# Will this change to a Trainium2 kernel pass its check?

The kernel runs 3 model parts in a row (tinyllama, hgrn, minicpm2) on the 8 cores of one Trainium2 chip. It is written with Tile and Bass and kept as a source tree under src/, which a build step joins into one file. The check builds it, runs it in the instruction-level simulator with the race detector on, and compares the outputs with a reference. The source before the change passes.

## The change

~~~diff
--- a/src/common/order.py
+++ b/src/common/order.py
@@ -14,6 +14,9 @@
         self.cx, self.passed = cx, {}
     def __call__(self, engine, *marks):
         for m in marks:
+            if isinstance(m, list):
+                self(engine, *m)
+                continue
             if m is None or m.section not in (None, self.cx.section):
                 continue
             key = engine.engine, m.sem.name, m.section
--- a/src/common/rows.py
+++ b/src/common/rows.py
@@ -10,6 +10,13 @@
     for h in range(2):
         out.append((lambda t, h=h: t[64 * h : 64 * h + 64, 8 * whole : 8 * whole + 4, at : at + width], rest[:, h]))
     return out
+def cut(pieces, step):
+    out = []
+    for part, src in pieces:
+        for lo in range(0, src.shape[1], step):
+            mid = slice(lo, min(lo + step, src.shape[1]))
+            out.append((lambda t, part=part, mid=mid: part(t)[:, mid], src[:, mid]))
+    return out
 def join_halves(cx, every, col, n, *after):
     v = every.rearrange("p (c h) f -> p c h f", h=2)
     cx.hold(cx.nc.scalar, *after)
--- a/src/common/stream.py
+++ b/src/common/stream.py
@@ -1,7 +1,7 @@
 from src.common.order import Mark
 class Load:
-    def __init__(self, name, shape, pieces):
-        self.name, self.shape, self.pieces = name, shape, pieces
+    def __init__(self, name, shape, pieces, calm=False):
+        self.name, self.shape, self.pieces, self.calm = name, shape, pieces, calm
         self.after, self.freed, self.mark, self.tile = [], None, None, None
     def bytes(self):
         n = 2
@@ -20,7 +20,8 @@
         self.cx, self.queue = cx, [x for x in loads if not isinstance(x, Pad)]
         self.loads = {x.name: x for x in loads if isinstance(x, Load)}
         self.sems = [cx.tc.alloc_semaphore(f"stream{k}") for k in range(self.SEMS)]
-        self.counts, self.sent = [0] * self.SEMS, 0
+        self.calm_sems = [cx.tc.alloc_semaphore(f"calm{k}") for k in range(2)]
+        self.counts, self.sent = {}, 0
         size = cx.arena.end["ring"] - cx.arena.start["ring"]
         head, live = 0, []
         for x in loads:
@@ -49,17 +50,24 @@
             if not x.pieces:
                 x.mark = [m for y in x.after for m in y.freed]
                 continue
-            k = self.sent % self.SEMS
-            self.sent += 1
-            if self.counts[k]:
-                cx.hold(nc.sync, Mark(self.sems[k], self.counts[k]))
             for y in x.after:
                 cx.hold(nc.sync, *y.freed)
-            for part, source in x.pieces:
-                source = source(nc.sync) if callable(source) else source
-                nc.sync.dma_start(out=part(x.tile), in_=source).then_inc(self.sems[k], 16)
-                self.counts[k] += 16
-            x.mark = Mark(self.sems[k], self.counts[k])
+            if x.calm:
+                for n, piece in enumerate(x.pieces):
+                    x.mark = [x.mark[-1] if n else None, self._send(x, [piece], self.calm_sems[n % 2])]
+            else:
+                self.sent += 1
+                x.mark = self._send(x, x.pieces, self.sems[self.sent % self.SEMS])
+    def _send(self, x, pieces, sem):
+        sp, count = self.cx.nc.sync, self.counts.get(sem.name, 0)
+        if count:
+            self.cx.hold(sp, Mark(sem, count))
+        for part, source in pieces:
+            source = source(sp) if callable(source) else source
+            sp.dma_start(out=part(x.tile), in_=source).then_inc(sem, 16)
+            count += 16
+        self.counts[sem.name] = count
+        return Mark(sem, count)
     def _may_go(self, x):
         return x.mark() is not None if isinstance(x, Gate) else callable(x) or all(y.freed is not None for y in x.after)
     def get(self, name):
--- a/src/hgrn/ffn_out.py
+++ b/src/hgrn/ffn_out.py
@@ -12,9 +12,6 @@
     cx.hold(nc.vector, m, s.x1[i])
     s.y1[i] = cx.dve.tick(nc.vector.tensor_tensor(p.y1[i][:], bank.f[:, 0:OWN], p.x1[:, i, :], ALU.add))
     cx.arena.wide.give(bank, s.y1[i])
-def send_rows(cx, s, *after):
-    p, tiles = s.p, []
-    for every, own in zip([*p.y0all, *p.y1all], [*p.y0, *p.y1]):
-        tiles.append((every[:], own[:]))
-    s.rows = cx.exchange.to_first("rows", tiles, *s.y0.values(), *s.y1.values(), *after)
+def send_rows(cx, name, tiles, rows, marks, *after):
+    return cx.exchange.to_first(name, [(every[:], own[:]) for every, own in zip(tiles, rows)], *marks.values(), *after)
 
--- a/src/hgrn/weights.py
+++ b/src/hgrn/weights.py
@@ -1,5 +1,5 @@
 from src.common.order import Mark
-from src.common.rows import paired, plain
+from src.common.rows import cut, paired, plain
 from src.common.stream import Load
 from src.common.types import ALU
 from src.hgrn.config import D, FF, HALF, OWN
@@ -11,7 +11,7 @@
         Load("yu_half", [128, 12, 2 * HALF], []),
         Load("yuf", [128, 12, 3 * OWN], yuf),
         Load("h_wgu", [128, 12, 2 * FF], paired(ins["w_mgate"], 0, FF, OWN) + paired(ins["w_mup"], FF, FF, OWN)),
-        Load("h_wd", [128, 4, D], plain(ins["w_mdown"])),
+        Load("h_wd", [128, 4, D], cut(plain(ins["w_mdown"]), 1), calm=True),
     ]
 def vectors(ins):
     return [("h_" + n, ins[n]) for n in ("g_a", "b_u", "b_f", "g_m")]
--- a/src/minicpm2/weights.py
+++ b/src/minicpm2/weights.py
@@ -1,5 +1,5 @@
 from src.common.order import Mark
-from src.common.rows import paired, plain
+from src.common.rows import cut, paired, plain
 from src.common.stream import Load
 from src.common.types import ALU
 from src.minicpm2.config import BLOCKS, E, FF, FF_BLOCKS, FF_ROWS, GROUPS, N, OWN, QKV
@@ -8,13 +8,15 @@
     qkv = []
     for n, lo, w in (("w_q", 0, OWN), ("w_k", OWN, E), ("w_v", OWN + E, E)):
         qkv += paired(ins[n], lo, w, OWN)
+    calm = lambda name, shape, pieces, step: Load(name, shape, cut(pieces, step), calm=True)
+    down = [(lambda t: t[:].rearrange("p (c j) n -> p c (j n)", j=FF_BLOCKS), ins["w_down"].rearrange("(c p j) n -> p c (j n)", p=FF_ROWS, j=FF_BLOCKS))]
     return [
-        Load("k3", [128, N, BLOCKS * E], cache("k_past")),
-        Load("wqkv3", [128, 12, QKV], qkv),
-        Load("v3", [128, N, BLOCKS * E], cache("v_past")),
-        Load("wo3", [64, 8 * GROUPS, OWN], plain(ins["w_o"], p=64)),
-        Load("wgu3", [128, 12, 2 * FF], paired(ins["w_gate"], 0, FF, OWN) + paired(ins["w_up"], FF, FF, OWN)),
-        Load("wd3", [FF_ROWS, 32, OWN], [(lambda t: t[:].rearrange("p (c j) n -> p c (j n)", j=FF_BLOCKS), ins["w_down"].rearrange("(c p j) n -> p c (j n)", p=FF_ROWS, j=FF_BLOCKS))]),
+        calm("k3", [128, N, BLOCKS * E], cache("k_past"), 3),
+        calm("wqkv3", [128, 12, QKV], qkv, 8),
+        calm("v3", [128, N, BLOCKS * E], cache("v_past"), 3),
+        calm("wo3", [64, 8 * GROUPS, OWN], plain(ins["w_o"], p=64), 12),
+        calm("wgu3", [128, 12, 2 * FF], paired(ins["w_gate"], 0, FF, OWN) + paired(ins["w_up"], FF, FF, OWN), 2),
+        calm("wd3", [FF_ROWS, 32, OWN], down, 2),
     ]
 def vectors(ins):
     return [("m_" + n, ins[n]) for n in ("g_a", "g_m")]
--- a/src/schedule.py
+++ b/src/schedule.py
@@ -21,10 +21,16 @@
             recurrence_feed_forward(cx, h)
         with cx.critical("decode_attention"):
             decode_attention(cx, h, m)
-        store_prompt(cx, h)
+        store_y0(cx, h)
         tc.no_sync_barrier()
-        with cx.critical("decode_feed_forward"):
-            decode_feed_forward(cx, m)
+        with cx.critical("decode_hidden"):
+            decode_hidden(cx, h, m)
+        store_y1(cx, h)
+        tc.no_sync_barrier()
+        with cx.critical("decode_last"):
+            m_ffn.ffn_out(cx, m)
+            cx.exchange.finish()
+            arrived(cx, [m.p.y2all], [m.y2all])
         cx.nc.sync.dma_start(out=outs[2][:, :], in_=m.p.y2all[:].rearrange("p c n -> p (c n)"))
 def states(cx):
     t, h, m = SimpleNamespace(), SimpleNamespace(), SimpleNamespace()
@@ -126,6 +132,7 @@
     m_entry.entry(cx, m)
     m.seen["x"] = m.xall
     m_project.clear_queries(cx, m)
+    y0_here = h_out.send_rows(cx, "y0r", h.p.y0all, h.p.y0, h.y0)
     run(keys)
     m_warm.warm_up(cx, m, 6)
     m_project.project(cx, m)
@@ -134,25 +141,25 @@
     m_warm.warm_up(cx, m, 10)
     m_values.values(cx, m)
     m_warm.warm_up(cx, m, 16)
-    h_out.send_rows(cx, h, m.mixall)
+    arrived(cx, h.p.y0all, [y0_here, m.mixall])
+def decode_hidden(cx, h, m):
     m_output.output(cx, m)
+    y1_here = h_out.send_rows(cx, "y1r", h.p.y1all, h.p.y1, h.y1, m.mixall)
     m_warm.warm_up(cx, m, 14)
-    arrived(cx, [*h.p.y0all, *h.p.y1all], [h.rows, m.x1all])
-def decode_feed_forward(cx, m):
     m_ffn.ffn_in(cx, m)
     m_warm.warm_up(cx, m, 12)
-    m_ffn.ffn_out(cx, m)
-    cx.exchange.finish()
-    arrived(cx, [m.p.y2all], [m.y2all])
+    arrived(cx, h.p.y1all, [y1_here, m.hall])
 def arrived(cx, tiles, marks):
     sp = cx.nc.sync
     cx.hold(sp, *marks)
     sp.clobber_nop([sp.lower_ap(t[:]) for t in tiles])
-def store_prompt(cx, h):
-    sp, (y0, y1, _) = cx.nc.sync, cx.outs
+def store_y0(cx, h):
+    sp, out = cx.nc.sync, cx.outs[0]
     for i in range(3):
-        rows = slice(128 * i, 128 * i + 128)
-        sp.dma_start(out=y0[rows, 0:NEXT_D].rearrange("t (c n) -> t c n", c=8), in_=h.p.y0all[i][:, :, 0:NEXT])
-        sp.dma_start(out=y0[rows, NEXT_D:].rearrange("t (c n) -> t c n", c=8), in_=h.p.y0all[i][:, :, NEXT:])
-        sp.dma_start(out=y1[rows, :], in_=h.p.y1all[i][:].rearrange("p c n -> p (c n)"))
+        rows = out[128 * i : 128 * i + 128, :]
+        sp.dma_start(out=rows[:, 0:NEXT_D].rearrange("t (c n) -> t c n", c=8), in_=h.p.y0all[i][:, :, 0:NEXT])
+        sp.dma_start(out=rows[:, NEXT_D:].rearrange("t (c n) -> t c n", c=8), in_=h.p.y0all[i][:, :, NEXT:])
+def store_y1(cx, h):
+    for i in range(3):
+        cx.nc.sync.dma_start(out=cx.outs[1][128 * i : 128 * i + 128, :], in_=h.p.y1all[i][:].rearrange("p c n -> p (c n)"))
 
~~~

## Review

The change splits weight loads, the row exchange and the prompt stores; a mark from another section is skipped without a wait. In schedule.py, where are the section borders, and what lies between them before the change?

~~~text
$ cat -n src/schedule.py | sed -n '1,80p'
1	from types import SimpleNamespace
2	from src.common.consts import Consts
3	from src.common.context import Context
4	from src.common.order import pause, run, step, weave
5	from src.common.pipes import warm
6	from src.common.stream import Gate, Stream
7	from src.common.vectors import Vectors, own_rows
8	from src.hgrn import ffn_in as h_in, ffn_out as h_out, gates as h_gates, output as h_output, plan as h_plan, weights as h_weights
9	from src.minicpm2 import cache as m_cache, entry as m_entry, ffn as m_ffn, output as m_output, plan as m_plan, project as m_project, scores as m_scores, values as m_values, warm as m_warm, weights as m_weights
10	from src.tinyllama.config import NEXT, NEXT_D
11	from src.tinyllama import attend as t_attend, entry as t_entry, ffn_in as t_in, ffn_out as t_out, output as t_output, plan as t_plan, project as t_project, weights as t_weights
12	def build(tc, ins, outs):
13	    cx = Context(tc, ins, outs)
14	    with cx.stack:
15	        t, h, m = states(cx)
16	        with cx.critical("prompt"):
17	            prompt(cx, t, h, m)
18	        with cx.critical("recurrence"):
19	            recurrence(cx, t, h)
20	        with cx.critical("recurrence_feed_forward"):
21	            recurrence_feed_forward(cx, h)
22	        with cx.critical("decode_attention"):
23	            decode_attention(cx, h, m)
24	        store_prompt(cx, h)
25	        tc.no_sync_barrier()
26	        with cx.critical("decode_feed_forward"):
27	            decode_feed_forward(cx, m)
28	        cx.nc.sync.dma_start(out=outs[2][:, :], in_=m.p.y2all[:].rearrange("p c n -> p (c n)"))
29	def states(cx):
30	    t, h, m = SimpleNamespace(), SimpleNamespace(), SimpleNamespace()
31	    ti, hi, mi = cx.inputs("tinyllama"), cx.inputs("hgrn"), cx.inputs("minicpm2")
32	    cx.consts = Consts(cx)
33	    names, pieces = own_rows(h_weights.vectors(hi) + m_weights.vectors(mi))
34	    t.vectors = h.vectors = m.vectors = Vectors(cx, "late", names, pieces, cx.nc.gpsimd)
35	    t.own = Vectors(cx, "own_g", ["g", "g+"], t_weights.own_pieces(cx, ti), cx.nc.gpsimd)
36	    t.gains = Vectors(cx, "gains", range(16), t_weights.gain_pieces(ti), cx.nc.scalar, step=4)
37	    gate = lambda d, i: Gate(lambda: d.get(i))
38	    tl, hl, ml = t_weights.loads(cx, ti), h_weights.loads(hi), m_weights.loads(mi)
39	    t.x1all, t.y0T, h.mixed, h.x1all, h.parts, m.seen = {}, {}, {}, {}, {}, {}
40	    rotary = lambda: t_weights.rotary(cx, t.p)
41	    t.mixed = {}
42	    order = [*tl[:6], rotary, *tl[6:-3], gate(t.x1all, 1), *tl[-3:], *hl[:-1], gate(h.x1all, 0), hl[-1], *ml[:4], gate(m.seen, "x"), *ml[4:]]
43	    cx.stream = Stream(cx, order)
44	    t.p = t_plan.plan(cx)
45	    h.p = h_plan.plan(cx, t.p)
46	    m.p = m_plan.plan(cx, h.p)
47	    for s, names in ((t, "r hT projected turned v qkT p_read pT_read attended mixT x1 x1_turned hid parts down y0"), (h, "prepared s x1 x1_turned hid y1")):
48	        for n in names.split():
49	            setattr(s, n, {})
50	    t.glu_done, t.next = None, h.p
51	    h.y0T, h.y0, h.trailed, h.done, h.gate_free = t.y0T, t.y0, [None, None], [None, None], [None, None]
52	    m.keys = {}
53	    return t, h, m
54	def prompt(cx, t, h, m):
55	    three = range(3)
56	    t.vectors.clear()
57	    cx.stream.advance()
58	    cx.consts.identity(t.gains.load)
59	    cx.consts.masks()
60	    cx.exchange.open()
61	    t.gains.turn()
62	    for i in three:
63	        t_entry.entry(cx, t, i)
64	    t_weights.shape_rotary(cx, t.p)
65	    t.own.load()
66	    t_weights.own_columns(cx, t.p)
67	    t.vectors.load(t.vectors.cleared)
68	    h_weights.bias(cx, h.p)
69	    m_weights.rotary(cx, m.p)
70	    projects, attends, outputs, x1s, ins, outs, t.ends = ([f(cx, t, i) for i in three] for f in (t_project.project, t_attend.attend, t_output.output, t_output.finish, t_in.ffn_in, t_out.ffn_out, t_out.finish))
71	    warm(cx, 8, t.p.hT[0][:, 0:4, :].rearrange("p k t -> p (k t)"), *t.hT[0])
72	    step(*projects[:2])
73	    run(projects[0])
74	    step(projects[2])
75	    run(projects[1])
76	    weave(attends[0], projects[2])
77	    step(attends[1], attends[1])
78	    run(outputs[0], attends[1])
79	    t.vectors.turn()
80	    t.own.turn()
~~~

Sections prompt, recurrence, recurrence_feed_forward, decode_attention and decode_feed_forward were shown, with store_prompt and a barrier before the last. What stands in decode_attention and the rest of schedule.py that the change rearranges?

~~~text
$ cat -n src/schedule.py | sed -n '80,157p'
80	    t.own.turn()
81	    step(attends[2], attends[2])
82	    run(outputs[1])
83	    step(x1s[0])
84	    weave(attends[2], x1s[0])
85	    run(outputs[2])
86	    step(x1s[1])
87	    t_in.join_columns(cx, t)
88	    weave(ins[0], x1s[1], pause(5), x1s[2])
89	    run(ins[1])
90	    h_weights.forget_bias(cx, h)
91	    m_weights.shape_rotary(cx, m.p)
92	    run(ins[2])
93	    run(outs[0])
94	    weave(outs[1], pause(4), t.ends[0])
95	    weave(outs[2], pause(4), t.ends[1])
96	def recurrence(cx, t, h):
97	    three = range(3)
98	    h.glu_done, h.trail_free = t.glu_done, [t.down[2]]
99	    h_gates.join_columns(cx, h)
100	    gates, h.x1s = ([f(cx, h, i) for i in three] for f in (h_gates.gates, h_output.finish))
101	    part = cx.exchange.ends("part")
102	    weave(gates[0], pause(5), t.ends[2])
103	    run(gates[1])
104	    run(h_output.output(cx, h, 0, 0, *part))
105	    h.msg_free, h.flow_free = cx.exchange.ends("y0"), [t.y0[2]]
106	    weave(gates[2], pause(6), h.x1s[0])
107	    run(h_output.output(cx, h, 1, 1, *part))
108	def recurrence_feed_forward(cx, h):
109	    ins = [h_in.ffn_in(cx, h, i) for i in range(3)]
110	    out = lambda i, slot, *before: h_out.ffn_out(cx, h, i, slot, *cx.exchange.ends(*before))
111	    weave(ins[0], h_output.output(cx, h, 2, 0, *cx.exchange.ends("s0")), pause(4), h.x1s[1])
112	    run(out(0, 1, "s1"))
113	    weave(ins[1], pause(5), h.x1s[2])
114	    run(out(1, 0, "s2"))
115	    h_out.finish(cx, h, 0)
116	    run(ins[2])
117	    run(out(2, 1, "half0"))
118	    cx.stream.free("h_wd", cx.pe.now())
119	def decode_attention(cx, h, m):
120	    keys = m_cache.turn_keys(cx, m)
121	    for _ in range(5):
122	        step(keys)
123	    h_out.finish(cx, h, 1)
124	    h_out.finish(cx, h, 2)
125	    m.y1, m.early_free, m.hidden_free = h.y1[2], [h.x1[2]], cx.pe.now()
126	    m_entry.entry(cx, m)
127	    m.seen["x"] = m.xall
128	    m_project.clear_queries(cx, m)
129	    run(keys)
130	    m_warm.warm_up(cx, m, 6)
131	    m_project.project(cx, m)
132	    m_warm.warm_up(cx, m, 4)
133	    m_scores.scores(cx, m)
134	    m_warm.warm_up(cx, m, 10)
135	    m_values.values(cx, m)
136	    m_warm.warm_up(cx, m, 16)
137	    h_out.send_rows(cx, h, m.mixall)
138	    m_output.output(cx, m)
139	    m_warm.warm_up(cx, m, 14)
140	    arrived(cx, [*h.p.y0all, *h.p.y1all], [h.rows, m.x1all])
141	def decode_feed_forward(cx, m):
142	    m_ffn.ffn_in(cx, m)
143	    m_warm.warm_up(cx, m, 12)
144	    m_ffn.ffn_out(cx, m)
145	    cx.exchange.finish()
146	    arrived(cx, [m.p.y2all], [m.y2all])
147	def arrived(cx, tiles, marks):
148	    sp = cx.nc.sync
149	    cx.hold(sp, *marks)
150	    sp.clobber_nop([sp.lower_ap(t[:]) for t in tiles])
151	def store_prompt(cx, h):
152	    sp, (y0, y1, _) = cx.nc.sync, cx.outs
153	    for i in range(3):
154	        rows = slice(128 * i, 128 * i + 128)
155	        sp.dma_start(out=y0[rows, 0:NEXT_D].rearrange("t (c n) -> t c n", c=8), in_=h.p.y0all[i][:, :, 0:NEXT])
156	        sp.dma_start(out=y0[rows, NEXT_D:].rearrange("t (c n) -> t c n", c=8), in_=h.p.y0all[i][:, :, NEXT:])
157	        sp.dma_start(out=y1[rows, :], in_=h.p.y1all[i][:].rearrange("p c n -> p (c n)"))
~~~

The old send_rows came once, after values, and one arrived in decode_attention covered y0all and y1all before store_prompt. How does context.py open a section, and what happens to semaphores and tiles at its end?

~~~text
$ cat -n src/common/context.py | sed -n '1,33p'
1	from contextlib import ExitStack, contextmanager
2	from src.common.arena import Arena
3	from src.common.exchange import Exchange
4	from src.common.order import Holds, Progress
5	class Context:
6	    def __init__(self, tc, ins, outs):
7	        self.tc, self.nc, self.ins, self.outs = tc, tc.nc, ins, outs
8	        self.stack = ExitStack()
9	        self.arena = Arena(tc.nc, self.stack)
10	        self.section, self.hold = None, Holds(self)
11	        self.pe, self.act, self.dve, self.pool = self.counters = [Progress(self, n) for n in ("pe", "act", "dve", "pool")]
12	        self.exchange = Exchange(self)
13	        self.pids = {}
14	        self.stream = self.consts = self.squared = None
15	    def pid(self, engine):
16	        if engine.engine not in self.pids:
17	            self.pids[engine.engine] = engine.partition_id()
18	        return self.pids[engine.engine]
19	    def progress(self):
20	        return [c.now() for c in self.counters]
21	    @contextmanager
22	    def critical(self, name):
23	        self.section, self.arena.touched, done = name, {}, {}
24	        for c in self.counters:
25	            c.count = 0
26	        with self.tc.tile_critical(name=name, done=done):
27	            yield
28	            for m in filter(None, self.progress()):
29	                done[m.sem, m.value] = [x.tensor[:] for x in self.arena.touched.values()]
30	    def hold_pool(self, *marks):
31	        self.hold(self.nc.gpsimd, self.pool.now(), *marks)
32	    def inputs(self, layer):
33	        return {k[len(layer) + 1 :]: v for k, v in self.ins.items() if k.startswith(layer + "_")}
~~~

Each section resets the engine counts and hands the touched tiles to Tile. How does exchange.py number, queue and mark the messages that the two new send_rows will use?

~~~text
$ cat -n src/common/exchange.py | sed -n '1,41p'
1	from concourse.replica_groups import get_cc_xor_peer_info
2	from src.common.order import Mark
3	from src.common.types import F32, I32
4	NODE = 128
5	class Exchange:
6	    ARRIVALS = 16
7	    def __init__(self, cx):
8	        self.cx, self.sent = cx, []
9	    def gather(self, name, every, mine, *after):
10	        return self._send(name, every, mine, after, repeat="R p f -> S p R f")
11	    def scatter(self, name, every, mine, *after):
12	        return self._send(name, every, mine, after, rearrange="R p (S f) -> S p R f")
13	    def _send(self, name, every, mine, after, **pattern):
14	        cx, pool = self.cx, self.cx.nc.gpsimd
15	        arrived, done = (cx.tc.alloc_semaphore(f"{name}_{end}") for end in ("in", "out"))
16	        cx.hold(pool, *after)
17	        pool.remote_dma_broadcast_einops(every.bitcast(I32), mine.bitcast(I32), remote_sem=arrived, local_sem=done, **pattern)
18	        end = Mark(done, pool.remote_dma_broadcast_local_sem_inc)
19	        self.sent.append((name, end))
20	        return Mark(arrived, self.ARRIVALS)
21	    def to_first(self, name, tiles, *after):
22	        cx, pool = self.cx, self.cx.nc.gpsimd
23	        arrived, done = (cx.tc.alloc_semaphore(f"{name}_{end}") for end in ("in", "out"))
24	        cx.hold(pool, *after)
25	        for arm in pool.switch_core_id(n=NODE):
26	            routes = [get_cc_xor_peer_info(arm.logical - arm.logical % 8 + r, r) for r in range(8)]
27	            total, mine = len(tiles) * sum(x.peer_dma_mask.bit_count() for x in routes), routes[arm.logical % 8]
28	            for every, own in tiles:
29	                pool.remote_dma(every[:, arm.logical % 8, :], own, remote_sem=arrived, local_sem=done, pid=mine.peer_pid, routing_id=mine.peer_routing_id, dma_engine_mask=mine.peer_dma_mask)
30	            pool.wait_ge(done, len(tiles) * mine.peer_dma_mask.bit_count())
31	            if arm.logical % 8:
32	                pool.sem_inc(arrived, total)
33	        return Mark(arrived, total)
34	    def open(self):
35	        cx, t = self.cx, self.cx.consts.minus_half
36	        every = cx.arena.tile("const", "hello", [128, 8, 1], F32)
37	        self.opened = self.gather("hello", every[:], t[:], cx.consts.half_ready)
38	    def ends(self, *kinds):
39	        return [end for name, end in self.sent if name.startswith(kinds)]
40	    def finish(self):
41	        self.cx.hold(self.cx.nc.gpsimd, self.opened, *self.ends(""))
~~~

to_first sends to the first core with no arrival wait of its own, and pool waits for its local end. Which tiles does arena.py count as touched, and how are addresses given?

~~~text
$ cat -n src/common/arena.py | sed -n '1,53p'
1	from src.common.types import BF16, F32, U8
2	AREAS = {
3	    "const": 7040,
4	    "ring": 121600,
5	    "early": 20128,
6	    "flow": 10368,
7	    "mix": 12288,
8	    "entry": 12416,
9	    "parts": 12288,
10	    "work": 16512,
11	}
12	class Placed:
13	    def __init__(self, arena, tensor):
14	        self.arena, self.tensor, self.name, self.shape = arena, tensor, tensor.name, tensor.shape
15	    def __getitem__(self, key):
16	        self.arena.touched[self.name] = self
17	        return self.tensor[key]
18	class Bank(Placed):
19	    f = property(lambda self: self[:])
20	    h = property(lambda self: self[:].bitcast(BF16))
21	class Ring:
22	    def __init__(self, banks):
23	        self.left = [(b, ()) for b in banks]
24	    def take(self):
25	        return self.left.pop(0)
26	    def give(self, bank, *marks):
27	        self.left.append((bank, marks))
28	class Arena:
29	    def __init__(self, nc, stack):
30	        self.nc, self.touched = nc, {}
31	        pad = -nc.sbuf_base % 32
32	        base = nc.sbuf_base + pad
33	        self.slab = stack.enter_context(nc.sbuf_tensor("arena", [128, pad + sum(AREAS.values())], U8))
34	        self.start, self.end, self.used = {}, {}, {}
35	        for name, size in AREAS.items():
36	            self.start[name], self.end[name], self.used[name] = base, base + size, base
37	            base += size
38	        self.banks = [Bank(self, stack.enter_context(nc.psum_tensor(f"bank{i}", [128, 512], F32))) for i in range(8)]
39	        self.small, self.wide = Ring(self.banks[0:2]), Ring(self.banks[2:8])
40	    def tile(self, area, name, shape, dtype=BF16, at=None):
41	        size = (4 if dtype == F32 else 2) * _product(shape[1:])
42	        offset = self.used[area] if at is None else self.start[area] + at
43	        assert offset + size <= self.end[area], f"{name}: {size} bytes at {offset - self.start[area]} of area {area}"
44	        if at is None:
45	            self.used[area] = -(-(offset + size) // 32) * 32
46	        return Placed(self, self.nc.alloc_sbuf_tensor_at(name, list(shape), dtype, offset=offset))
47	    def reuse(self, area, at=0):
48	        self.used[area] = self.start[area] + at
49	def _product(xs):
50	    n = 1
51	    for x in xs:
52	        n *= x
53	    return n
~~~

Indexing a placed tile marks it touched, and Tile gets those tensors with the final counts of the engines that pass filter(None); the arena lines gave eight areas and eight banks. Where does hgrn/plan.py place y0all, y1all, y0 and y1, and over what earlier tiles?

~~~text
$ cat -n src/hgrn/plan.py | sed -n '1,27p'
1	from types import SimpleNamespace
2	from src.common.types import F32
3	def plan(cx, before):
4	    tile, three, arena = cx.arena.tile, range(3), cx.arena
5	    p = SimpleNamespace(junk=before.junk, glu=before.glu, row=before.row, y0=before.y0)
6	    p.b_f, p.b_o = tile("const", "b_f2", [128, 2], F32), tile("const", "b_o2", [128, 192])
7	    p.cols = tile("const", "cols2", [128, 16], F32)
8	    p.y0T = [tile("entry", f"y0T{i}", [128, 8, 258], at=4128 * i) for i in three]
9	    p.mixed = [tile("parts", f"mixed2_{i}", [128, 8, 192], at=4096 * i) for i in three]
10	    p.x1all = [tile("entry", f"x1all2_{i}", [128, 8, 258], at=4128 * i) for i in three]
11	    p.parts = [tile("parts", f"parts2_{i}", [128, 8, 192], at=4096 * i) for i in three]
12	    p.y0all, p.y1all = before.mixed, p.parts
13	    p.gate = tile("work", "gate_a", [128, 3, 128], F32, at=8192), tile("work", "gate_b", [64, 3, 128], F32, at=9728)
14	    p.soft = tile("work", "soft_a", [128, 3, 128], F32, at=11264), tile("work", "soft_b", [64, 3, 128], F32, at=12800)
15	    p.hid = [tile("work", f"hid2_{i}", [128, 512], at=at) for i, at in enumerate((6144, 7168, 14336))]
16	    p.stage = [tile("work", f"stage_h{i}", [128, 8, 192], at=3072 * i) for i in range(2)]
17	    arena.reuse("early", 13312)
18	    p.trail = [tile("early", f"trail{i}", [128, 2, 128], F32) for i in range(2)]
19	    p.sm = [tile("early", f"sm{i}", [128, 256]) for i in three]
20	    p.xb = [tile("early", f"xb2_{i}", [128, 192]) for i in range(2)]
21	    arena.reuse("early", 17920)
22	    p.x1m = [tile("early", f"x1m2_{i}", [128, 258]) for i in three]
23	    arena.reuse("flow")
24	    p.x1 = tile("flow", "x1_2", [128, 3, 192], F32)
25	    p.res = tile("flow", "res2", [128, 3, 192], F32)
26	    p.y1 = [tile("flow", f"y1_{i}", [128, 192]) for i in three]
27	    return p
~~~

In hgrn/plan.py y0all is the earlier layer's mixed list, y1all is parts2 in area parts, and y0 comes from the earlier plan. Open hazards: marks skipped over the new section borders, counter semaphores reused per section, list marks, early row sends into y0all. tile_critical takes done as semaphore and value pairs. Where do the pages in docs/ tell of critical sections and done=?

~~~text
$ grep -rnE 'tile_critical|critical section|critical body|`done`|done=|clobber_nop' docs
(library or docs, not printed)
~~~

The grep pointed to 02-tile.md, with critical sections with done= at lines 135 to 180 and a rule 13 on signals that can leave ahead of some earlier work of their core. What conditions do those lines set for done, and what do they leave to the kernel?

~~~text
$ cat -n docs/trainium-docs/programming-models/02-tile.md | sed -n '133,188p'
(library or docs, not printed)
~~~

Lines 149 to 180 showed that with done= Tile holds a body's instruction back until prior work on its own operands is done, and a remote DMA until prior work on every tensor of the body is; the order inside the body, accesses that no operand shows and increments from other cores are among the things left to the kernel. Which lines of src/ touch the mixed tiles that become y0all, or place a tile in area mix?

~~~text
$ grep -rnE '\bmixed\b|"mix"|p\.y0\b|p\.y1\b|\bhere\b' src
src/minicpm2/warm.py:4:    w, here = cx.stream.get("wqkv3")
src/minicpm2/warm.py:5:    warm(cx, count, w[:, 0, 0:QKV], here)
src/minicpm2/output.py:7:    w, here = cx.stream.get("wo3")
src/minicpm2/output.py:10:    m = cx.pe.tick(chain(cx, bank.f[0:N, 0:OWN], [(x[:, k // GROUPS, N * (k % GROUPS) : N * (k % GROUPS) + N], w[:, k, :]) for k in range(8 * GROUPS)], {0: [*free, here, s.mixall]}))
src/minicpm2/values.py:6:    v, here = cx.stream.get("v3")
src/minicpm2/values.py:19:    cx.hold(nc.tensor, *free, end, here, s.v)
src/minicpm2/project.py:11:    w, here = cx.stream.get("wqkv3")
src/minicpm2/project.py:17:    m = cx.pe.tick(chain(cx, bank.f[0:N, 0:QKV], [(t, w[:, k, :]) for k, t in enumerate(operand(x))], {0: [*free, here, s.xall], 8: [joined]}))
src/minicpm2/ffn.py:10:    w, here = cx.stream.get("wgu3")
src/minicpm2/ffn.py:17:        m = cx.pe.tick(chain(cx, bank.f[0:N, 0:FF], [(t, w[:, k, FF * h : FF * h + FF]) for k, t in enumerate(operand(x))], {0: [*free, here, s.x1all], 8: [joined]}))
src/minicpm2/ffn.py:31:    w, here = cx.stream.get("wd3")
src/minicpm2/ffn.py:33:    m = cx.pe.tick(chain(cx, bank.f[0:N, 0:OWN], [(p.hall[:, k // FF_BLOCKS, N * (k % FF_BLOCKS) : N * (k % FF_BLOCKS) + N], w[:, k, :]) for k in range(8 * FF_BLOCKS)], {0: [*free, here, s.hall]}))
src/minicpm2/cache.py:8:    k, here = cx.stream.get("k3")
src/minicpm2/cache.py:11:        bank, m = turn(cx, blocks, here)
src/minicpm2/entry.py:7:    y, pick = p.y1[2], cx.consts.eye[:, FIRST : FIRST + N]
src/schedule.py:39:    t.x1all, t.y0T, h.mixed, h.x1all, h.parts, m.seen = {}, {}, {}, {}, {}, {}
src/schedule.py:41:    t.mixed = {}
src/common/arena.py:7:    "mix": 12288,
src/common/consts.py:20:        here = self.load(self.eye32, np.eye(128))
src/common/consts.py:26:        cx.hold(nc.vector, here)
src/common/consts.py:30:        here = self.load(self.mask32, np.where(t[None, :] > t[:, None], MASKED, 0.0))
src/common/consts.py:32:        cx.hold(nc.vector, here)
src/tinyllama/ffn_out.py:11:    here = [mark for _, mark in w]
src/tinyllama/ffn_out.py:13:    s.parts[i] = yield from send_partial(cx, f"part{i}", p.stage[slot], p.parts[i], groups_of(NEXT, REST), hid, rows, *here, s.hid[i], s.attended[2], *cx.exchange.ends("mix"))
src/tinyllama/ffn_out.py:21:    y = p.y0[i]
src/tinyllama/output.py:8:    w, here = cx.stream.get("wo")
src/tinyllama/output.py:10:    s.mixed[i] = yield from send_partial(cx, f"mix{i}", p.stage[i % 2], p.mixed[i], groups_of(NEXT, REST), lhs, [w[:, k, :] for k in range(2)], here, s.mixT[i], *cx.exchange.ends(f"mix{i - 2}"))
src/tinyllama/output.py:15:    bank, m = add_parts(cx, p.mixed[i], slice(0, T), s.mixed[i])
src/tinyllama/project.py:11:        w, here = cx.stream.get(n)
src/tinyllama/project.py:12:        waits[0].append(here)
src/tinyllama/plan.py:24:    p.y0 = [tile("flow", f"y0_{i}", [128, 256]) for i in three]
src/tinyllama/plan.py:27:    p.mixed = [tile("mix", f"mixed{i}", [128, 8, 256]) for i in three]
src/tinyllama/ffn_in.py:8:        w, here = cx.stream.get(n)
src/tinyllama/ffn_in.py:9:        cx.hold_pool(here, *room)
src/tinyllama/ffn_in.py:15:    w, here = cx.stream.get(("w_gate", "w_up")[b % 2])
src/tinyllama/ffn_in.py:17:    return (lambda k: w[:, k, c : c + 128]), here
src/tinyllama/ffn_in.py:27:        block, here = _block(cx, s, b)
src/tinyllama/ffn_in.py:29:        waits = [*free, here, arrived]
src/tinyllama/entry.py:7:    x, here = cx.stream.get(f"x{i}")
src/tinyllama/entry.py:12:        bank, m = turn(cx, [(lambda h, k=k: h[:, 128 * k : 128 * k + 128], x[:, c : c + 512 - STEP + 1 : STEP]) for k, c in enumerate(cols)], here)
(58 lines in all)
~~~

The grep over the mixed tiles showed that add_parts reads mixed. What does hgrn/ffn_out.py do with the h_wd mark, which becomes a list, and where is y1 written?

~~~text
$ cat -n src/hgrn/ffn_out.py | sed -n '1,19p'
1	from src.common.reduce import add_parts, groups_of, send_partial
2	from src.common.types import ALU
3	from src.hgrn.config import BLOCKS, OWN, T
4	def ffn_out(cx, s, i, slot, *free):
5	    p = s.p
6	    w, here = cx.stream.get("h_wd")
7	    hid = [p.hid[i][:, T * k : T * k + T] for k in range(BLOCKS)]
8	    s.parts[i] = yield from send_partial(cx, f"half{i}", p.stage[slot], p.parts[i], groups_of(OWN), hid, [w[:, k, :] for k in range(BLOCKS)], here, s.hid[i], *free)
9	def finish(cx, s, i):
10	    nc, p = cx.nc, s.p
11	    bank, m = add_parts(cx, p.parts[i], slice(0, T), s.parts[i])
12	    cx.hold(nc.vector, m, s.x1[i])
13	    s.y1[i] = cx.dve.tick(nc.vector.tensor_tensor(p.y1[i][:], bank.f[:, 0:OWN], p.x1[:, i, :], ALU.add))
14	    cx.arena.wide.give(bank, s.y1[i])
15	def send_rows(cx, s, *after):
16	    p, tiles = s.p, []
17	    for every, own in zip([*p.y0all, *p.y1all], [*p.y0, *p.y1]):
18	        tiles.append((every[:], own[:]))
19	    s.rows = cx.exchange.to_first("rows", tiles, *s.y0.values(), *s.y1.values(), *after)
~~~

finish reads parts, which is y1all, through add_parts. Does reduce.py pass the h_wd list on whole, and which engine reads the parts and mixed tiles?

~~~text
$ cat -n src/common/reduce.py | sed -n '1,33p'
1	from src.common.types import ACT
2	def groups_of(own, rest=0):
3	    out = [(slice(2 * own * j, 2 * own * (j + 1)), lambda t, j=j: t[:, 2 * j : 2 * j + 2, 0:own], own) for j in range(4)]
4	    if rest:
5	        out.append((slice(8 * own, 8 * (own + rest)), lambda t: t[:, :, own : own + rest], rest))
6	    return out
7	def send_partial(cx, name, stage, every, groups, lhs, weights, *after):
8	    nc, pe, ends = cx.nc, cx.nc.tensor, []
9	    for j, (cols, part, shape) in enumerate(groups):
10	        bank, free = cx.arena.wide.take()
11	        cx.hold(pe, *free, *after)
12	        width = cols.stop - cols.start
13	        for k, (lhsT, w) in enumerate(zip(lhs, weights)):
14	            inst = pe.matmul(bank.f[:, 0:width], lhsT, w[:, cols], start=k == 0, stop=k == len(lhs) - 1)
15	        m = cx.pe.tick(inst)
16	        src = bank.f[:, 0:width].rearrange("p (c n) -> p c n", n=shape)
17	        if j % 2:
18	            cx.hold(nc.vector, m, *after)
19	            end = cx.dve.tick(nc.vector.tensor_copy(part(stage), src))
20	        else:
21	            cx.hold(nc.scalar, m, *after)
22	            end = cx.act.tick(nc.scalar.activation(part(stage), src, ACT.Copy))
23	        cx.arena.wide.give(bank, end)
24	        ends.append(end)
25	        yield
26	    return cx.exchange.scatter(name, every[:], stage[:].rearrange("p c n -> p (c n)"), *ends)
27	def add_parts(cx, every, rows, arrived):
28	    pe, n = cx.nc.tensor, every.shape[2]
29	    bank, free = cx.arena.wide.take()
30	    cx.hold(pe, *free, arrived, cx.consts.ready)
31	    for c in range(8):
32	        inst = pe.matmul(bank.f[0 : rows.stop - rows.start, 0:n], cx.consts.eye[:, rows], every[:, c, :], start=c == 0, stop=c == 7)
33	    return bank, cx.pe.tick(inst)
~~~

send_partial passes the list to hold, and add_parts reads on PE. In minicpm2/entry.py, does the gather that pool issues ahead of the early y0 send depend on y1[2], which needs the partial sums of the first core?

~~~text
$ cat -n src/minicpm2/entry.py | sed -n '1,24p'
1	from src.common.norm import squares
2	from src.common.types import ACT, F32
3	from src.minicpm2.config import FIRST, HALF, N, OWN
4	def entry(cx, s):
5	    nc, p = cx.nc, s.p
6	    gains = s.vectors.col("m_g_a", 2)
7	    y, pick = p.y1[2], cx.consts.eye[:, FIRST : FIRST + N]
8	    (rows, free_rows), (cols, free_cols) = cx.arena.wide.take(), cx.arena.small.take()
9	    cx.hold(nc.tensor, s.y1, *free_rows, *free_cols)
10	    nc.tensor.matmul(cols.f[:, 0:N], y[:, 0:128], pick, start=True, stop=True)
11	    m = cx.pe.tick(nc.tensor.matmul(cols.f[0:HALF, N : 2 * N], y[:, 128:OWN], pick, start=True, stop=True))
12	    r = cx.pe.tick(nc.tensor.matmul(rows.f[0:N, 0:OWN], pick, y[:], start=True, stop=True))
13	    for x in p.xm:
14	        cx.hold_pool(*s.early_free)
15	        clear = cx.pool.tick(nc.gpsimd.memset(x[:], 0.0))
16	    cx.hold(nc.scalar, m, clear)
17	    cx.act.tick(nc.scalar.activation(p.xm[0][:, 0:N], cols.f[:, 0:N], ACT.Copy, scale=gains[:, 0:1]))
18	    end = cx.act.tick(nc.scalar.activation(p.xm[0][0:HALF, N : 2 * N], cols.f[0:HALF, N : 2 * N], ACT.Copy, scale=gains[0:HALF, 1:2]))
19	    cx.arena.small.give(cols, end)
20	    cx.hold(nc.vector, r, *s.early_free)
21	    s.res = cx.dve.tick(nc.vector.tensor_copy(p.res[:], rows.f[0:N, 0:OWN]))
22	    cx.arena.wide.give(rows, s.res)
23	    stat = squares(cx, p.junk[0:N, 0:OWN], p.res[:], p.xm[0][0:N].bitcast(F32)[:, N : N + 1], s.res)
24	    s.xall = cx.exchange.gather("x3", p.xall[0][:], p.xm[0][:], end, stat)
~~~

entry.py line 24 makes the x3 gather follow y1[2]. The run is to answer: does the changed kernel pass, or does a section border, a list mark or an early row send break it?

## Verdict

1. The change cuts loads into pieces on two calm semaphores, sends y0 before project and y1 after output, and splits decoding into three sections.
2. List marks: hold recurses; send_partial passes the list to it. SP waits for a calm semaphore's count before reusing it, so the last two marks cover earlier pieces.
3. Early y0 into y0all: before, mixall ordered it. Now the gather at entry.py line 24 needs y1[2], summed from all cores' parts; on the first core PE issues those partial products after add_parts reads mixed. The hgrn plan places nothing else in area mix.
4. y1all is parts2, read by finish on PE; y1r still holds mixall.
5. Skipped marks: banks lose their waits at the new borders. Indexing marks them touched, and Tile orders later accesses by the done values (02-tile.md lines 153, 154).
6. The risk that weighs most is step 3, the lost mixall wait; it closes through y1[2]. Still open, weighed as small: the semaphore total, the ring offsets of wgu3 and wd3, and the descriptor rings with two switches.

Forecast: passes.

## The check

~~~text
tile_stack_tinyllama_hgrn_minicpm2.py: 45 modules, 1526 lines
Relative error of output 0 in the simulator: 4.346e-03
Relative error of output 1 in the simulator: 6.054e-03
Relative error of output 2 in the simulator: 5.971e-03
1 passed
~~~

## What the pass rests on

The kernel passed, and the list marks held; the review did not show whether two DMAs from one engine's queue count as ordered. Do the pages in docs/ say if a later DMA's completion covers an earlier DMA of that queue?

~~~text
$ grep -rnE 'same (DMA )?(queue|ring)|out of order|order.{0,40}DMAs|DMAs.{0,60}order|FIFO|race detector.{0,80}DMA' docs
(library or docs, not printed)
~~~

05-dma-engines.md lines 423 to 427 showed that a later descriptor's completion within one queue does not vouch for an earlier one's writes; the semaphore's full increment does. The question for this run: does the race detector stop the kernel when a calm load's mark names the last piece alone?

A calm load alternates its pieces between two semaphores, and between its pieces SP waits only for the earlier count of the same semaphore, so the last two pieces may be in flight together. The list mark guards this: its first entry covers the last piece but one. With the last entry alone, a reader on PE, such as send_partial on h_wd or turn on k3, waits for one calm semaphore and not for the other piece's. The race detector should report a write by an SP DMA, if nothing orders it with that PE read.

~~~diff
--- a/src/common/stream.py
+++ b/src/common/stream.py
@@ -54,7 +54,7 @@
                 cx.hold(nc.sync, *y.freed)
             if x.calm:
                 for n, piece in enumerate(x.pieces):
-                    x.mark = [x.mark[-1] if n else None, self._send(x, [piece], self.calm_sems[n % 2])]
+                    x.mark = [self._send(x, [piece], self.calm_sems[n % 2])]
             else:
                 self.sent += 1
                 x.mark = self._send(x, x.pieces, self.sems[self.sent % self.SEMS])
~~~

Data race: the build should succeed and the run should stop with a RaceCondition between the SP DMA of a calm load's last piece but one, likely in h_wd, and a PE read of that tile.

~~~text
tile_stack_tinyllama_hgrn_minicpm2.py: 45 modules, 1526 lines
E   concourse.bass_interp.WorkerRaceCondition: Worker process crashed during simulation: 2 (exit code 1), 3 (exit code 1), 4 (exit code 1), 5 (exit code 1), 6 (exit code 1), 7 (exit code 1), 8 (exit code 1)
E   Worker 2 raised bass_rust.SemaphoreRace: Pool (I-5835) clears semaphore 119:calm0 from 416 to 0 but is not ordered after these increments of it, which may then land after it:
E     SP (I-4101) (incremented it to 416)
E   (The other workers' errors are in this exception's `raised`, and on stderr.)
1 failed
~~~

## Why

In src/common/stream.py a calm load's pieces alternate between calm0 and calm1; SP waits for a semaphore's earlier count before reusing it, and the list mark names the last two pieces. Without the first entry, the last piece but one is waited for just by SP before its semaphore's next use, and the final one has no next use. The failed run bears this out: worker 2 raised SemaphoreRace, Pool's clear of calm0 from 416 not ordered after SP's increment. The runs isolate neither a data hazard nor the early sends or borders.

The try slipped in forecasting a data race with a PE read; the message names a semaphore race.

In these runs, kernels passed when each load's mark, with SP's earlier waits, covered every piece's increments; the one whose calm marks omitted the last piece but one failed.

Read before the verdict: src/schedule.py:1-80, src/schedule.py:80-157, src/common/context.py:1-33, src/common/exchange.py:1-41, src/common/arena.py:1-53, src/hgrn/plan.py:1-27, docs/trainium-docs/programming-models/02-tile.md:133-188, src/hgrn/ffn_out.py:1-19, src/common/reduce.py:1-33, src/minicpm2/entry.py:1-24.
